# Will this change to a Trainium2 kernel pass its check?

The kernel runs 3 model parts in a row (tinystar, lstm, stablelm) on the 8 cores of one Trainium2 chip. It is written with Tile and Bass and kept as a source tree under src/, which a build step joins into one file. The check builds it, runs it in the instruction-level simulator with the race detector on, and compares the outputs with a reference. The source before the change passes.

## The change

~~~diff
--- /dev/null
+++ b/src/common/warm.py
@@ -0,0 +1,8 @@
+def warm(s, arena, bank, lhs, rhs, n):
+    s.claim(s.pe, bank)
+    for _ in range(n):
+        last = s.lanes.nc.tensor.matmul(arena.bank(bank), lhsT=lhs, rhs=rhs, start=True, stop=True)
+    if n:
+        s.pe.mark(last)
+        s.done(s.pe, arena.pairs[bank // 2])
+
--- a/src/duet.py
+++ b/src/duet.py
@@ -1,5 +1,6 @@
 from src.common import norm
 from src.common.order import Section
+from src.common.warm import warm
 from src.lstm import cell, project, start, steps
 from src.stablelm import attend, heads, load, output
 class Duet:
@@ -34,24 +35,30 @@
         heads.turned(s, self.arena, self.c, self.sl)
     def qkv(self, part):
         return lambda s: heads.project(s, self.arena, self.c, self.sl, part)
+    def warm(self, n):
+        def piece(s):
+            warm(s, self.arena, 7, self.c.ident[:], self.ls.w_back[:, 0, :], n)
+            s.done(s.pe, self.c.ident)
+        return piece
     def pieces(self):
         low, high = (0, 1), (2, 3)
         return (
-            (self.pump(1), self.second_drive, self.own_inputs(0), self.turn(2)),
-            (self.pump(1), self.by_step(2), self.by_step(3), self.own_inputs(1), self.drive(1, low), self.drive(1, high), self.turn(2)),
-            (self.pump(1), self.by_step(4), self.project(0), self.first_rows, self.turn(3)),
-            (self.pump(1), self.by_step(5), self.own_inputs(2), self.drive(2, low), self.drive(2, high), self.statistics, self.turn(1)),
-            (self.pump(1), self.turned, self.by_step(6), self.turn(3)),
-            (self.pump(1), self.by_step(7), self.own_inputs(3), self.drive(3, low), self.drive(3, high), self.turn(1)),
-            (self.qkv(0), self.project(1), self.turn(2)),
-            (self.qkv(1), self.project(2), self.turn(2)),
+            (self.pump(2), self.second_drive, self.own_inputs(0), self.turn(2), self.warm(5)),
+            (self.pump(2), self.by_step(2), self.by_step(3), self.own_inputs(1), self.drive(1, low), self.drive(1, high), self.turn(2), self.warm(5)),
+            (self.pump(2), self.by_step(4), self.project(0), self.first_rows, self.turn(3), self.warm(5)),
+            (self.pump(2), self.by_step(5), self.own_inputs(2), self.drive(2, low), self.drive(2, high), self.statistics, self.turn(1), self.warm(5)),
+            (self.pump(2), self.turned, self.by_step(6), self.turn(3), self.warm(5)),
+            (self.pump(2), self.by_step(7), self.own_inputs(3), self.drive(3, low), self.drive(3, high), self.turn(1), self.warm(5)),
+            (self.pump(2), self.qkv(0), self.project(1), self.turn(2), self.warm(5)),
+            (self.pump(2), self.qkv(1), self.project(2), self.turn(2), self.warm(5)),
         )
     def sends(self):
         ls, sl, gather = self.ls, self.sl, self.exchange.gather
         inputs = lambda n: lambda: start.send_inputs(ls, self.exchange, n)
         rows = lambda i: lambda: self.outputs.rows(self.exchange, ls, i)
-        return ((inputs(2), inputs(3)), (inputs(4),), (lambda: gather(sl.x[:], ls.first[:]), inputs(5)), (inputs(6),), (inputs(7),), (rows(0),),
-                (rows(1),), (rows(2),))
+        tokens = lambda: self.outputs.tokens(self.exchange, ls)
+        return ((inputs(2), inputs(3)), (inputs(4),), (lambda: gather(sl.x[:], ls.first[:]), inputs(5)), (inputs(6),), (inputs(7),),
+                (rows(0), tokens), (rows(1),), (rows(2),))
     def run(self, x, outputs):
         self.outputs = outputs
         lanes, arena, c, ls, sl = self.lanes, self.arena, self.c, self.ls, self.sl
@@ -61,7 +68,7 @@
             steps.run(lanes, arena, c, ls, n, self.exchange, self.turn(3), pieces, sends)
             if n == 3:
                 norm.power(lanes, c, sl, self.exchange.cc.last_trigger)
-        outputs.tokens(self.exchange, ls)
+        outputs.store_tokens()
         with Section(lanes, "last_rows") as s:
             queries = heads.rotate(s, self.sl)
             self.qkv(2)(s)
@@ -71,7 +78,7 @@
             self.keys.turn(s, 32 - self.keys.next)
             self.project(3)(s)
         outputs.rows(self.exchange, ls, 3)
-        outputs.store(0)
+        outputs.store_rows()
         with Section(lanes, "decode") as s:
             d = attend.Decode(s, arena, c, sl)
             d.prepare()
--- a/src/outputs.py
+++ b/src/outputs.py
@@ -12,9 +12,9 @@
         exchange.gather(self.y0[:, :, :], ls.y0[:])
     def rows(self, exchange, ls, i):
         exchange.gather(self.y1[i][:, :, :], ls.y1[i][:].rearrange("b t u -> b (t u)"))
-    def store(self, n):
-        if n == 0:
-            self.nc.sync.dma_start(out=self.outs[0].rearrange("(i c) d -> i c d", c=8), in_=self.y0[:, :, :])
+    def store_tokens(self):
+        self.nc.sync.dma_start(out=self.outs[0].rearrange("(i c) d -> i c d", c=8), in_=self.y0[:, :, :])
+    def store_rows(self):
         for i, t in enumerate(self.y1):
             for k in range(2):
                 first = (2 * i + k) * SEQS
--- a/src/stablelm/output.py
+++ b/src/stablelm/output.py
@@ -1,5 +1,6 @@
 from src.common.order import Section
 from src.common.types import P, Alu
+from src.common.warm import warm
 from src.stablelm.config import KT, OWN
 WARM = 8
 def run(lanes, arena, c, p, half):
@@ -13,10 +14,8 @@
         s.dve.wait(s.pe, n)
         s.dve.mark(nc.vector.tensor_tensor(p.y2[rows, :], p.xown[rows, :], ps, Alu.add))
         if half == 0:
-            for _ in range(WARM):
-                last = nc.tensor.matmul(arena.bank(6), lhsT=c.ident[:], rhs=p.w_o[:, 0:2, :], start=True, stop=True)
-            s.pe.mark(last)
-            s.done(s.pe, c.ident, arena.pairs[3])
+            warm(s, arena, 6, c.ident[:], p.w_o[:, 0:2, :], WARM)
+            s.done(s.pe, c.ident)
         s.done(s.pe, p.w_o, p.mixall[half], arena.pairs[2])
         s.done(s.dve, p.y2, p.xown, arena.pairs[2])
 
--- a/src/tinystar/attend.py
+++ b/src/tinystar/attend.py
@@ -1,5 +1,6 @@
 from src.common.order import Section
 from src.common.types import P, Act, Alu, Axis
+from src.common.warm import warm
 from src.tinystar.config import E, GROUPS, JT, PER, ROWS, upper
 PASS = (3, 1, 2, 0)
 class Attend:
@@ -140,6 +141,7 @@
         stream.pump(s, loads)
         a.top(0)
         for n in range(1, 4):
+            warm(s, arena, 3, c.ident[:], p.qt[:, 0, :], 2)
             a.score(n)
             a.top(n)
             if n == 1:
--- a/src/tinystar/project.py
+++ b/src/tinystar/project.py
@@ -1,6 +1,7 @@
 from src.common import norm
 from src.common.order import Section
 from src.common.types import P, Act, Alu
+from src.common.warm import warm
 from src.tinystar.config import B_A, B_KV, B_Q, D, E, G_A, HALF, HEADS, KT, PER, ROWS, SCALE
 def normed(s, arena, c, p, l, gain, bias):
     vec = p.vec[l]
@@ -62,6 +63,7 @@
         queries(s, arena, p, l, p.slots.take(), tiles)
         if l:
             cached.turn(s, 1)
+            warm(s, arena, 7, c.ident[:], p.wkv[l][:, 0:4, :], 6)
         s.done(s.dve, p.ht, p.rstd)
         s.done(s.act, p.ht)
 
~~~

## Review

The diff adds a helper, warm, that calls s.claim, s.done and s.pe.mark; the files that import it also import Section from src/common/order.py. This read asks what claim waits for, what done records for a tile, and whether two done records on one tile from one engine may clash.

~~~text
$ cat -n src/common/order.py | sed -n '1,80p'
1	class Lane:
2	    def __init__(self, engine, sem):
3	        self.engine, self.sem, self.n, self.seen = engine, sem, 0, {}
4	    def mark(self, inst, by=1):
5	        inst.then_inc(self.sem, by)
6	        self.n += by
7	        return self.n
8	    def wait(self, other, n):
9	        if n > self.seen.get(other, 0):
10	            self.engine.wait_ge(other.sem, n)
11	            self.seen[other] = n
12	    def wait_self(self):
13	        self.wait(self, self.n)
14	class Lanes:
15	    def __init__(self, tc):
16	        nc = tc.nc
17	        self.tc, self.nc = tc, nc
18	        self.pe = Lane(nc.tensor, tc.alloc_semaphore("lane_pe"))
19	        self.act = Lane(nc.scalar, tc.alloc_semaphore("lane_act"))
20	        self.dve = Lane(nc.vector, tc.alloc_semaphore("lane_dve"))
21	        self.pool = Lane(nc.gpsimd, tc.alloc_semaphore("lane_pool"))
22	        self.sp = Lane(nc.sync, None)
23	        self.dmas = []
24	    def dma(self, name):
25	        lane = Lane(None, self.tc.alloc_semaphore(name))
26	        self.dmas.append(lane)
27	        return lane
28	class Section:
29	    def __init__(self, lanes, name):
30	        self.lanes, self.name, self.keys, self.credits, self.arrivals = lanes, name, {}, {}, {}
31	        self.ends, self.hands = {}, []
32	        self.pe, self.act, self.dve, self.pool, self.sp = lanes.pe, lanes.act, lanes.dve, lanes.pool, lanes.sp
33	    def _all(self):
34	        return [self.pe, self.act, self.dve, self.pool, self.sp, *self.lanes.dmas]
35	    def __enter__(self):
36	        for lane in self._all():
37	            lane.n, lane.seen = 0, {}
38	        self.guard = self.lanes.tc.tile_critical(name=self.name, done=self.keys)
39	        self.guard.__enter__()
40	        return self
41	    def done(self, lane, *tensors):
42	        self.ends.setdefault(lane, {}).update((t.name, t) for t in tensors)
43	    def hand(self, lane, *tensors, skip=0):
44	        self.hands.append((lane, lane.n + skip, tensors))
45	    def give(self, what, lane, n=None):
46	        self.credits.setdefault(what, []).append((lane, lane.n if n is None else n))
47	    def claim(self, lane, *what):
48	        for one in what:
49	            for other, n in self.credits.pop(one, ()):
50	                lane.wait(other, n)
51	    def arrived(self, lane, tensor):
52	        for dma, n in self.arrivals.get(tensor.name, ()):
53	            lane.wait(dma, n)
54	    def load(self, lane, out, in_, *tensors, engine=None, run=None):
55	        cap = {"max_dma_last_dim": run} if run else {}
56	        n = lane.mark((engine or self.lanes.nc.sync).dma_start(out=out, in_=in_, **cap), 16)
57	        if tensors:
58	            self.done(lane, *tensors)
59	        return n
60	    def __exit__(self, *args):
61	        if args[0] is None:
62	            for lane, n, tensors in self.hands:
63	                self.keys.setdefault((lane.sem, min(n, lane.n)), []).extend(t[:] for t in tensors)
64	            for lane in self._all():
65	                if lane.n:
66	                    self.keys.setdefault((lane.sem, lane.n), []).extend(t[:] for t in self.ends.get(lane, {}).values())
67	        return self.guard.__exit__(*args)
~~~

Section.claim (lines 47-50) waits only for credits given under the same key and deletes them, and done (lines 41-42) merges tensors by name, so repeated records do not clash. The diff puts warm on bank 7 last in each group of src/duet.py; what else in that file runs beside it, and through which modules?

~~~text
$ cat -n src/duet.py | sed -n '1,80p'
1	from src.common import norm
2	from src.common.order import Section
3	from src.lstm import cell, project, start, steps
4	from src.stablelm import attend, heads, load, output
5	class Duet:
6	    def __init__(self, lanes, arena, c, ls, sl, keys, stream, exchange):
7	        self.lanes, self.arena, self.c, self.ls, self.sl, self.stream, self.exchange = lanes, arena, c, ls, sl, stream, exchange
8	        self.keys = keys
9	        self.own = [lanes.dma(f"own{i}") for i in range(5)]
10	    def turn(self, n):
11	        return lambda s: self.keys.turn(s, n)
12	    def pump(self, n):
13	        return lambda s: self.stream.pump(s, n)
14	    def drive(self, i, quarters, step=(0, 1)):
15	        return lambda s: cell.drive(s, self.arena, self.c, self.ls, i, quarters, step)
16	    def second_drive(self, s):
17	        s.pe.wait(s.dve, s.dve.n)
18	        self.drive(0, range(4), (1,))(s)
19	    def by_step(self, n):
20	        return lambda s: s.give(("inputs", n // 2), s.dve, cell.by_step(s, s.dve, self.ls, n // 2, n % 2))
21	    def own_inputs(self, i):
22	        def piece(s):
23	            s.sp.wait(s.dve, s.dve.n)
24	            project.own_columns(s, self.c, self.ls, i, self.own[i])
25	        return piece
26	    def project(self, i):
27	        return lambda s: project.pair(s, self.arena, self.c, self.ls, i, 7)
28	    def first_rows(self, s):
29	        project.first_rows(s, self.arena, self.c, self.ls, 6)
30	    def statistics(self, s):
31	        heads.statistics(s, self.sl)
32	        load.own_input(s, self.c, self.sl, self.own[4])
33	    def turned(self, s):
34	        heads.turned(s, self.arena, self.c, self.sl)
35	    def qkv(self, part):
36	        return lambda s: heads.project(s, self.arena, self.c, self.sl, part)
37	    def pieces(self):
38	        low, high = (0, 1), (2, 3)
39	        return (
40	            (self.pump(1), self.second_drive, self.own_inputs(0), self.turn(2)),
41	            (self.pump(1), self.by_step(2), self.by_step(3), self.own_inputs(1), self.drive(1, low), self.drive(1, high), self.turn(2)),
42	            (self.pump(1), self.by_step(4), self.project(0), self.first_rows, self.turn(3)),
43	            (self.pump(1), self.by_step(5), self.own_inputs(2), self.drive(2, low), self.drive(2, high), self.statistics, self.turn(1)),
44	            (self.pump(1), self.turned, self.by_step(6), self.turn(3)),
45	            (self.pump(1), self.by_step(7), self.own_inputs(3), self.drive(3, low), self.drive(3, high), self.turn(1)),
46	            (self.qkv(0), self.project(1), self.turn(2)),
47	            (self.qkv(1), self.project(2), self.turn(2)),
48	        )
49	    def sends(self):
50	        ls, sl, gather = self.ls, self.sl, self.exchange.gather
51	        inputs = lambda n: lambda: start.send_inputs(ls, self.exchange, n)
52	        rows = lambda i: lambda: self.outputs.rows(self.exchange, ls, i)
53	        return ((inputs(2), inputs(3)), (inputs(4),), (lambda: gather(sl.x[:], ls.first[:]), inputs(5)), (inputs(6),), (inputs(7),), (rows(0),),
54	                (rows(1),), (rows(2),))
55	    def run(self, x, outputs):
56	        self.outputs = outputs
57	        lanes, arena, c, ls, sl = self.lanes, self.arena, self.c, self.ls, self.sl
58	        start.turned(lanes, arena, c, ls, x, self.exchange)
59	        start.start_state(lanes, arena, c, ls)
60	        for n, (pieces, sends) in enumerate(zip(self.pieces(), self.sends())):
61	            steps.run(lanes, arena, c, ls, n, self.exchange, self.turn(3), pieces, sends)
62	            if n == 3:
63	                norm.power(lanes, c, sl, self.exchange.cc.last_trigger)
64	        outputs.tokens(self.exchange, ls)
65	        with Section(lanes, "last_rows") as s:
66	            queries = heads.rotate(s, self.sl)
67	            self.qkv(2)(s)
68	            self.keys.turn(s, 2)
69	            heads.spread(s, self.arena, self.c, self.sl, queries)
70	            self.stream.pump(s, len(self.stream.loads) - self.stream.sent)
71	            self.keys.turn(s, 32 - self.keys.next)
72	            self.project(3)(s)
73	        outputs.rows(self.exchange, ls, 3)
74	        outputs.store(0)
75	        with Section(lanes, "decode") as s:
76	            d = attend.Decode(s, arena, c, sl)
77	            d.prepare()
78	            for g in range(4):
79	                d.scores(g)
80	            for g in range(4):
~~~

The lines show pump, drive, first_rows, turned, qkv and turn in the same groups; bank 7 goes to project.pair, bank 6 to first_rows. Pump counts rise from six ones to eight twos. From the names pump, claim and give: where are the stream's loads built, and which keys name bank 7 or its pair?

~~~text
$ grep -rnE 'def pump|Stream\(|\.loads\b|\.claim\(|\.give\(|w_back|\by0\b' src
src/duet.py:12:    def pump(self, n):
src/duet.py:20:        return lambda s: s.give(("inputs", n // 2), s.dve, cell.by_step(s, s.dve, self.ls, n // 2, n % 2))
src/duet.py:70:            self.stream.pump(s, len(self.stream.loads) - self.stream.sent)
src/outputs.py:7:        self.y0 = nc.dram_tensor("y0all", [P, 8, D], BF16, addr_space="Shared")
src/outputs.py:10:        return [self.y0[:, :, :], *(t[:, :, :] for t in self.y1)]
src/outputs.py:12:        exchange.gather(self.y0[:, :, :], ls.y0[:])
src/outputs.py:17:            self.nc.sync.dma_start(out=self.outs[0].rearrange("(i c) d -> i c d", c=8), in_=self.y0[:, :, :])
src/tinystar/project.py:36:        s.claim(s.pe, 2 + n)
src/tinystar/project.py:47:            s.give(2 + n, lane)
src/tinystar/ffn.py:24:        s.claim(s.pe, bank)
src/tinystar/out.py:7:def round_tokens(lanes, p, y0):
src/tinystar/out.py:10:        s.act.mark(nc.scalar.copy(y0[:, 0:HALF], p.x[0][:]))
src/tinystar/out.py:11:        s.dve.mark(nc.vector.tensor_copy(y0[:, HALF:D], p.x[1][:]))
src/tinystar/out.py:12:        s.done(s.act, p.x[0], y0)
src/tinystar/out.py:13:        s.done(s.dve, p.x[1], y0)
src/schedule.py:19:    first, second = tinystar_load.loads(ins, ts, 0), tinystar_load.loads(ins, ts, 1)
src/schedule.py:27:    w_back, w_in, h0a, h0b, c0, *rest = lstm_load.loads(ins, c, ls)
src/schedule.py:30:    return [*first, wkv, *keys[0], w_q1, w_o1, *second[3:9], w_back, w_in, *keys[1], *keys[2], *keys[3], *second[9:], *keys[4], *start,
src/schedule.py:38:    stream = Stream(lanes)
src/common/norm.py:20:    s.claim(s.pe, bank)
src/common/stream.py:14:            s.give(t.name, s.pe)
src/common/stream.py:30:        self.loads, self.sent = [], 0
src/common/stream.py:32:        self.loads += loads
src/common/stream.py:33:    def pump(self, s, n=1):
src/common/stream.py:34:        for load in self.loads[self.sent:self.sent + n]:
src/common/stream.py:37:            s.claim(s.sp, *load.names)
src/lstm/start.py:9:        ready = [s.act.mark(nc.scalar.copy(p.y0[:, 0:half], x[0][:])), s.dve.mark(nc.vector.tensor_copy(p.y0[:, half:], x[1][:]))]
src/lstm/start.py:17:                last = nc.tensor.transpose(ps[:, f * P:(f + 1) * P], p.y0[:, at:at + P], c.ident[:])
src/lstm/start.py:24:        s.done(s.act, p.y0, arena.pairs[3])
src/lstm/start.py:25:        s.done(s.dve, p.y0, arena.pairs[3])
src/lstm/start.py:26:        s.done(s.pe, p.y0, c.ident, arena.pairs[3])
src/lstm/project.py:10:    s.claim(s.pe, bank)
src/lstm/project.py:23:    s.give(bank, s.act, s.act.mark(nc.scalar.copy(p.y1[i][:].rearrange("p t u -> p (t u)"), ps)))
src/lstm/project.py:31:    s.claim(s.pe, bank)
src/lstm/project.py:34:    s.give(bank, s.dve, s.dve.mark(nc.vector.tensor_copy(p.first[:], ps)))
src/lstm/cell.py:18:    s.claim(s.pe, ("inputs", i), ("gates", i % 2))
src/lstm/cell.py:33:            last = nc.tensor.matmul(gates[:, at:at + SEQS], lhsT=p.w_back[:, k, q * P:(q + 1) * P], rhs=state[:, k, :], start=i + t == 0 and q % 2 == 0 and k == 0,
src/lstm/cell.py:37:    s.done(s.pe, p.w_back, arena.pairs[i % 2])
src/lstm/cell.py:46:    s.give(("gates", i % 2), s.act, tan)
src/lstm/plan.py:19:        self.y0 = arena.region("act", skip=46080).take("y0", [P, FT * P], BF16)
(53 lines in all)
~~~

The grep shows src/schedule.py:19-38 building the load list and the Stream, and pump at src/common/stream.py:33-37 sending the next n loads after a claim on their names. With pumps raised from one to two, which loads in src/schedule.py go out early?

~~~text
$ cat -n src/schedule.py | sed -n '1,80p'
1	from src.common.arena import Arena
2	from src.common.consts import Consts
3	from src.common.exchange import Exchange
4	from src.common.order import Lanes, Section
5	from src.common.stream import Stream
6	from src.duet import Duet
7	from src.outputs import Outputs
8	from src.lstm import load as lstm_load
9	from src.lstm.config import STEPS
10	from src.lstm.plan import Plan as LstmPlan
11	from src.stablelm import load as stablelm_load
12	from src.stablelm.keys import Keys
13	from src.stablelm.plan import Plan as StablelmPlan
14	from src.tinystar import layers as tinystar
15	from src.tinystar import load as tinystar_load
16	from src.tinystar.plan import Plan as TinystarPlan
17	SENDS = 2 + STEPS + STEPS + 1 + 1 + STEPS // 2 + 2 + 1
18	def all_loads(ins, c, ts, ls, sl):
19	    first, second = tinystar_load.loads(ins, ts, 0), tinystar_load.loads(ins, ts, 1)
20	    halves = stablelm_load.cache(sl.keys, ins["stablelm_k_past"], 2)
21	    keys = [halves[i:i + 2] for i in range(0, len(halves), 2)]
22	    values = stablelm_load.cache(sl.values, ins["stablelm_v_past"], 2)
23	    w_q, w_k, w_v, w_o = stablelm_load.weights(ins, sl)
24	    slots = ts.slots.tensors
25	    for load in values[12:14]:
26	        load.over(sl.w[2])
27	    w_back, w_in, h0a, h0b, c0, *rest = lstm_load.loads(ins, c, ls)
28	    start = [c0.over(slots[6]), *rest, w_v.over(slots[6]), h0a.over(slots[0]), w_q.over(slots[0]), h0b.over(slots[1]), w_k.over(slots[1])]
29	    wkv, w_q1, w_o1 = second[:3]
30	    return [*first, wkv, *keys[0], w_q1, w_o1, *second[3:9], w_back, w_in, *keys[1], *keys[2], *keys[3], *second[9:], *keys[4], *start,
31	            *(half for pair in keys[5:] for half in pair), *values, w_o]
32	def run(tc, ins, outs):
33	    nc = tc.nc
34	    arena, lanes = Arena(nc), Lanes(tc)
35	    ts, ls, sl = TinystarPlan(arena), LstmPlan(arena), StablelmPlan(arena)
36	    outputs = Outputs(nc, outs)
37	    c = Consts(lanes, arena)
38	    stream = Stream(lanes)
39	    stream.add(all_loads(ins, c, ts, ls, sl))
40	    keys = Keys(lanes, arena, c, sl)
41	    buffers = [*(t[:] for t in (*ts.kvall, *ls.xt, *ls.state, sl.x, *sl.mixall, sl.y2all)), *outputs.buffers()]
42	    vectors = lanes.dma("sl_vectors")
43	    with Exchange(tc, SENDS, buffers) as exchange:
44	        def between():
45	            with Section(lanes, "sl_small") as s:
46	                stablelm_load.small(s, ins, sl, vectors)
47	        def before_last():
48	            with Section(lanes, "sl_columns") as s:
49	                stablelm_load.columns(s, arena, c, sl, 4)
50	        tinystar.run(lanes, arena, c, ts, stream, exchange, ins, between, before_last, keys)
51	        Duet(lanes, arena, c, ls, sl, keys, stream, exchange).run(ts.x, outputs)
52	    nc.sync.dma_start(out=outs[2][:, :], in_=sl.y2all[:].rearrange("b r n -> b (r n)"))
~~~

Lines 20-31 of src/schedule.py send the key halves, then the value halves, then w_o; lines 25-26 order values 12 and 13 over sl.w[2], while other values carry no such marking there. From sl.keys, sl.values and sl.w: where does the plan place them, and over which tiles?

~~~text
$ cat -n src/stablelm/plan.py | sed -n '1,60p'
1	from src.common.types import BF16, F32, P
2	from src.stablelm.config import BATCH, CHUNK, GROUPS, HALF, HEADS, KT, OWN, PER, ROT, RUN
3	KB = 1024
4	VALUES = (("ring", 18 * KB), ("ring", 27 * KB), ("ring", 36 * KB), ("ring", 45 * KB), ("raw", 0), ("ring", 0), ("ring", 54 * KB), ("raw", 8 * KB))
5	class Plan:
6	    def __init__(self, arena):
7	        const = arena.region("const", skip=14 * KB + 512)
8	        self.rows = const.take("sl_rows", [2 * KT, P], BF16)
9	        self.vec = const.take("sl_vec", [P, 2 * KT], F32)
10	        self.bias = const.take("sl_bias", [1, 3 * OWN], BF16)
11	        self.cs16 = const.take("sl_cs16", [P, 4, ROT], BF16)
12	        self.cs = const.take("sl_cs", [P, 4, ROT], F32)
13	        self.stack = const.take("sl_stack", [P, OWN // HEADS], BF16)
14	        self.place = const.take("sl_place", [P, PER], F32)
15	        self.quarter = const.take("sl_quarter", [P, GROUPS], F32)
16	        self.w = [arena.region("ring", skip=skip * KB).take(f"sl_w{n}", [P, KT, OWN], BF16) for n, skip in (("q", 0), ("k", 9), ("v", 54))]
17	        self.w_o = arena.region("ring", skip=9 * KB).take("sl_w_o", [P, KT, OWN], BF16)
18	        keys = arena.region("keys")
19	        self.keys = [keys.take(f"sl_k{i}", [P, CHUNK, RUN], BF16) for i in range(BATCH // CHUNK)]
20	        self.values = [arena.region(name, skip=skip).take(f"sl_v{i}", [P, CHUNK, RUN], BF16) for i, (name, skip) in enumerate(VALUES)]
21	        early = arena.region("act")
22	        self.x = early.take("sl_x", [P, 8, P], BF16)
23	        self.xown = early.take("sl_xown", [P, OWN], BF16)
24	        self.st = early.take("sl_st", [P, 2, 6], F32)
25	        self.mv = early.take("sl_mv", [P, 2], F32)
26	        self.rstd = early.take("sl_rstd", [P, 1], F32)
27	        self.stat = early.take("sl_stat", [P, 8, GROUPS], F32)
28	        early = arena.region("act", skip=3 * KB)
29	        self.qkv = early.take("sl_qkv", [P, 3 * OWN], F32)
30	        self.rot = early.take("sl_rot", [P, 2, 8 * 2 * ROT], F32)
31	        self.qd = early.take("sl_qd", [P, HEADS, P], BF16)
32	        self.qx = early.take("sl_qx", [P, 8, BATCH], BF16)
33	        self.xn = arena.region("act", skip=43904).take("sl_xn", [P, HALF], BF16)
34	        late = arena.region("act", skip=12 * KB)
35	        self.quarters = late.take("sl_quarters", [P, GROUPS, P], F32)
36	        self.turned = late.take("sl_turned", [P, GROUPS, P], F32)
37	        self.back = late.take("sl_back", [P, GROUPS, P], BF16)
38	        self.weights = late.take("sl_weights", [P, GROUPS, P], BF16)
39	        self.px = [late.take(f"sl_px{g}", [P, 2, 8, PER], BF16) for g in range(GROUPS)]
40	        self.y2all = late.take("sl_y2all", [P, 8, OWN], BF16)
41	        self.ht = arena.region("act", skip=26112).take("sl_ht", [P, KT, P], BF16)
42	        late = arena.region("act", skip=26112)
43	        self.m1 = late.take("sl_m1", [P, HEADS, P], BF16)
44	        self.mix32 = late.take("sl_mix32", [P, OWN], F32)
45	        self.mixb = late.take("sl_mixb", [P, OWN], BF16)
46	        self.mixt = [late.take(f"sl_mixt{i}", [P, 2, P // 2], BF16) for i in range(2)]
47	        self.y2 = late.take("sl_y2", [P, OWN], BF16)
48	        self.conv = late.take("sl_conv", [P, 2, P], F32)
49	        self.mixall = [late.take(f"sl_mixall{i}", [P, 8, 2, P // 2], BF16) for i in range(2)]
~~~

src/stablelm/plan.py:4, 16 and 20 put sl_v5 at ring 0, the same offset as sl_wq, and sl_v6 at ring 54 KB, the same as sl_wv. Whether a pump reaches them beside a projection depends on the count sent before Duet: which calls pump?

~~~text
$ grep -rnE 'pump\(|loads = |\.stream\.|stream\.(add|sent|send|loads)|\.over\(|def over|self\.over|def cache|Load\(|return \[|names|\.arrived\(|LOADS|ring|range\(lo' src
src/duet.py:12:    def pump(self, n):
src/duet.py:13:        return lambda s: self.stream.pump(s, n)
src/duet.py:40:            (self.pump(1), self.second_drive, self.own_inputs(0), self.turn(2)),
src/duet.py:41:            (self.pump(1), self.by_step(2), self.by_step(3), self.own_inputs(1), self.drive(1, low), self.drive(1, high), self.turn(2)),
src/duet.py:42:            (self.pump(1), self.by_step(4), self.project(0), self.first_rows, self.turn(3)),
src/duet.py:43:            (self.pump(1), self.by_step(5), self.own_inputs(2), self.drive(2, low), self.drive(2, high), self.statistics, self.turn(1)),
src/duet.py:44:            (self.pump(1), self.turned, self.by_step(6), self.turn(3)),
src/duet.py:45:            (self.pump(1), self.by_step(7), self.own_inputs(3), self.drive(3, low), self.drive(3, high), self.turn(1)),
src/duet.py:70:            self.stream.pump(s, len(self.stream.loads) - self.stream.sent)
src/outputs.py:10:        return [self.y0[:, :, :], *(t[:, :, :] for t in self.y1)]
src/tinystar/start.py:39:        stream.pump(s, 2)
src/tinystar/plan.py:40:        ring = arena.region("ring")
src/tinystar/plan.py:41:        self.slots = Slots([ring.take(f"ts_w{i}", [P, 6, D], BF16) for i in range(7)])
src/tinystar/ffn.py:13:            s.arrived(s.pe, weights[k // 6])
src/tinystar/ffn.py:50:        stream.pump(s, loads[0])
src/tinystar/ffn.py:64:        stream.pump(s, loads[1])
src/tinystar/attend.py:140:        stream.pump(s, loads)
src/tinystar/load.py:10:    return Load(p.wkv[l], (p.wkv[l][:, :, 0:E], view("tinystar_w_k")), (p.wkv[l][:, :, E:P], view("tinystar_w_v")))
src/tinystar/load.py:42:    loads = [p.slots.load(view("tinystar_w_q")), p.slots.halves(w_o[0], w_o[1])]
src/tinystar/load.py:45:    return [key_value_weights(ins, p, l), *blocks(ins, p, l)]
src/schedule.py:26:        load.over(sl.w[2])
src/schedule.py:28:    start = [c0.over(slots[6]), *rest, w_v.over(slots[6]), h0a.over(slots[0]), w_q.over(slots[0]), h0b.over(slots[1]), w_k.over(slots[1])]
src/schedule.py:30:    return [*first, wkv, *keys[0], w_q1, w_o1, *second[3:9], w_back, w_in, *keys[1], *keys[2], *keys[3], *second[9:], *keys[4], *start,
src/schedule.py:39:    stream.add(all_loads(ins, c, ts, ls, sl))
src/common/arena.py:7:    "ring": (17 * KB + 47616, 63 * KB),
src/common/stream.py:4:        self.tensor, self.copies, self.names, self.run = tensor, copies, [tensor.name], run
src/common/stream.py:5:    def over(self, *tensors):
src/common/stream.py:6:        self.names += [t.name for t in tensors]
src/common/stream.py:18:        return Load(t, (t[:], view))
src/common/stream.py:22:        return Load(load.tensor, (load.tensor[0:half], low), (load.tensor[half:], high))
src/common/stream.py:29:        self.rings = [lanes.dma(f"ring{i}") for i in range(RING)]
src/common/stream.py:33:    def pump(self, s, n=1):
src/common/stream.py:35:            lane = self.rings[self.sent % RING]
src/common/stream.py:37:            s.claim(s.sp, *load.names)
src/common/order.py:34:        return [self.pe, self.act, self.dve, self.pool, self.sp, *self.lanes.dmas]
src/common/consts.py:12:        scratch = arena.region("ring")
src/lstm/plan.py:27:        self.h0 = [arena.region("ring", skip=(8 + 9 * i) * 1024).take(f"ls_h0{i}", [SEQS, HID // 2], BF16) for i in range(2)]
src/lstm/plan.py:28:        late = arena.region("ring", skip=62 * 1024)
src/lstm/load.py:7:    return Load(w, *((w[:, :, q * P:(q + 1) * P], view[:, g, bass.ds(pid, 1), :, :].rearrange("p c k u -> p (c k) u")) for q, g in enumerate(GATES)))
src/lstm/load.py:12:    b_in = Load(p.b_in, *((p.b_in[:, q * P:(q + 1) * P], bias[:, g, bass.ds(c.pid, 1), :].rearrange("o c u -> o (c u)")) for q, g in enumerate(GATES)))
(68 lines in all)
~~~

The grep placed key_value_weights and blocks at src/tinystar/load.py:10-45, pump calls at src/tinystar/start.py:39, attend.py:140 and ffn.py:50 and 64. With which counts does src/tinystar pump?

~~~text
$ grep -rnE 'loads|slots\.load|slots\.halves|Load\(|pump|w_o\[|def blocks|in range\(2\)|\bfor .* in .*(range|enumerate)|layers|LOADS|attend\(|ffn\.|attend\.run|yield|return' src/tinystar
src/tinystar/layers.py:5:    for l in range(LAYERS):
src/tinystar/layers.py:10:        attend.run(lanes, arena, c, p, l, stream, (7, 14)[l])
src/tinystar/layers.py:17:        ffn.run(lanes, arena, c, p, l, keys, stream, ((1, 6), (1, 12))[l])
src/tinystar/config.py:14:    return h // 6, h % 6
src/tinystar/start.py:7:    for g in range(P // ROWS):
src/tinystar/start.py:22:    for j in range(2):
src/tinystar/start.py:36:    tokens, vectors = lanes.dma("tokens"), [lanes.dma(f"vectors{l}") for l in range(LAYERS)]
src/tinystar/start.py:39:        stream.pump(s, 2)
src/tinystar/start.py:42:        for h in range(2):
src/tinystar/start.py:50:    return gap, vectors
src/tinystar/project.py:10:    for h, lane in enumerate((s.dve, s.act)):
src/tinystar/project.py:12:        n = norm.turn(s, c, 6 + h, ps, [p.xn[:, k::KT] for k in range(3 * h, 3 * h + 3)], ready)
src/tinystar/project.py:14:        for i in range(3):
src/tinystar/project.py:18:    return tiles
src/tinystar/project.py:20:    for k in range(KT):
src/tinystar/project.py:23:    return s.pe.mark(last)
src/tinystar/project.py:34:    for n in range(HEADS // 2):
src/tinystar/project.py:38:        for half, lane in enumerate((s.act, s.dve)):
src/tinystar/plan.py:7:        self.x = [act.take(f"ts_x{h}", [P, D // 2], F32) for h in range(2)]
src/tinystar/plan.py:24:        self.pt = [act.take(f"ts_pt{i}", [P, 512], BF16) for i in range(4)]
src/tinystar/plan.py:36:        self.rows = [const.take(f"ts_rows{l}", [1, 2 * D], BF16) for l in range(LAYERS)]
src/tinystar/plan.py:37:        self.vrows = [const.take(f"ts_vrows{l}", [VECTORS - B_Q, P], BF16) for l in range(LAYERS)]
src/tinystar/plan.py:38:        self.vec16 = [const.take(f"ts_vec16{l}", [P, B_Q], BF16) for l in range(LAYERS)]
src/tinystar/plan.py:39:        self.vec = [const.take(f"ts_vec{l}", [P, VECTORS], F32) for l in range(LAYERS)]
src/tinystar/plan.py:41:        self.slots = Slots([ring.take(f"ts_w{i}", [P, 6, D], BF16) for i in range(7)])
src/tinystar/ffn.py:9:    for h in range(2):
src/tinystar/ffn.py:11:        for k in range(n):
src/tinystar/ffn.py:23:    for g, bank in enumerate(UP_BANKS):
src/tinystar/ffn.py:27:        for i in range(4):
src/tinystar/ffn.py:30:            for k in range(KT):
src/tinystar/ffn.py:38:        for i in range(4):
src/tinystar/ffn.py:43:    return groups
src/tinystar/ffn.py:44:def run(lanes, arena, c, p, l, cached, stream, loads):
src/tinystar/ffn.py:50:        stream.pump(s, loads[0])
src/tinystar/ffn.py:60:        ups = [p.slots.take() for _ in range(4)]
src/tinystar/ffn.py:64:        stream.pump(s, loads[1])
src/tinystar/ffn.py:65:        downs = [p.slots.take() for _ in range(4)]
src/tinystar/attend.py:8:        self.scored, self.topped, self.based, self.turned, self.weighed, self.mixed = ({} for _ in range(6))
src/tinystar/attend.py:10:        self.order = [(g, m) for g in range(GROUPS) for m in PASS]
src/tinystar/attend.py:25:        for j in range(JT):
(62 lines in all)
~~~

Pump counts are printed: 2 in start.py:39, (7, 14) at layers.py:10 and ((1, 6), (1, 12)) at layers.py:17; the full list lengths did not print. The hunks put a pump before qkv and a bank-7 warm after it: which banks, credits and waits do heads.project and heads.turned use?

~~~text
$ cat -n src/stablelm/heads.py | sed -n '1,62p'
1	from src.common import norm
2	from src.common.types import P, Act, Alu, Axis
3	from src.stablelm.config import BATCH, E, EPS, GROUPS, HALF, HEADS, KT, OWN, PER, ROT
4	def halves(p):
5	    x = p.x[:].rearrange("b r n -> b (r n)")
6	    return [x[:, h * 512:(h + 1) * 512] for h in range(2)]
7	def statistics(s, p):
8	    norm.stats(s, halves(p), p, EPS)
9	    s.done(s.dve, p.x)
10	def turned(s, arena, c, p):
11	    ready = [norm.centre(s, p.xn[:, h * 512:(h + 1) * 512], x, p) for h, x in enumerate(halves(p))]
12	    s.done(s.dve, p.mv, p.rstd, p.xn, p.x)
13	    for h, lane in enumerate((s.dve, s.act)):
14	        ps = arena.bank16(6 + h)
15	        n = norm.turn(s, c, 6 + h, ps, [p.xn[:, k * P:(k + 1) * P] for k in range(4 * h, 4 * h + 4)], ready[h])
16	        lane.wait(s.pe, n)
17	        for k in (*range(4 * h, 4 * h + 4), *range(8 + 4 * h, 12 + 4 * h)):
18	            i = k % 4
19	            norm.scale(s, lane, p.ht[:, k, :], ps[:, i * P:(i + 1) * P], p.vec[:, k:k + 1], p.vec[:, KT + k:KT + k + 1])
20	        s.give(6 + h, lane)
21	        s.done(lane, p.ht, p.vec, arena.pairs[3])
22	    s.done(s.pe, p.xn, c.ident, arena.pairs[3])
23	def project(s, arena, c, p, n):
24	    nc = s.lanes.nc
25	    bank, cols = 6 + n % 2, slice(n * OWN, (n + 1) * OWN)
26	    s.claim(s.pe, bank)
27	    ps = arena.bank(bank)[:, 0:OWN]
28	    for k in range(KT):
29	        nc.tensor.matmul(ps, lhsT=p.ht[:, k, :], rhs=p.w[n][:, k, :], start=k == 0, stop=False)
30	    k = s.pe.mark(nc.tensor.matmul(ps, lhsT=c.ones[:, 0:P], rhs=p.bias[:, cols], start=False, stop=True))
31	    s.give(p.w[n].name, s.pe, k)
32	    lane, do = (s.dve, nc.vector.tensor_copy) if n % 2 else (s.act, nc.scalar.copy)
33	    lane.wait(s.pe, k)
34	    s.give(bank, lane, lane.mark(do(p.qkv[:, cols], ps)))
35	    s.done(s.pe, p.ht, p.w[n], p.bias, c.ones, arena.pairs[3])
36	    s.done(lane, p.qkv, arena.pairs[3])
37	def rotate(s, p):
38	    nc = s.lanes.nc
39	    x = p.qkv[:, 0:2 * OWN].rearrange("p (h t r) -> p h t r", h=2 * HEADS, r=ROT)[:, :, 0:2, :]
40	    a, b = (p.rot[:, i, :].rearrange("p (h t r) -> p h t r", t=2, r=ROT) for i in range(2))
41	    s.dve.mark(nc.vector.tensor_tensor(a, x, p.cs[:, 0:2, :].unsqueeze(1).to_broadcast([P, 2 * HEADS, 2, ROT]), Alu.mult))
42	    for t in range(2):
43	        one = p.cs[:, 2 + t:3 + t, :].to_broadcast([P, 2 * HEADS, ROT])
44	        s.dve.mark(nc.vector.tensor_tensor(b[:, :, t, :], x[:, :, 1 - t, :], one, Alu.mult))
45	    s.dve.wait_self()
46	    n = s.dve.mark(nc.vector.tensor_tensor(x, a, b, Alu.add))
47	    s.dve.wait_self()
48	    q, k = p.qkv[:, 0:OWN], p.qkv[:, OWN:2 * OWN]
49	    s.dve.mark(nc.vector.tensor_tensor(k, q, k, Alu.mult))
50	    s.dve.wait_self()
51	    s.dve.mark(nc.vector.tensor_reduce(p.stat[:, 7, :], k.rearrange("p (h e) -> p h e", e=E), axis=Axis.X, op=Alu.add))
52	    s.act.wait(s.dve, n)
53	    for t in range(2):
54	        n = s.act.mark(nc.scalar.copy(p.qd[:, :, t * E:(t + 1) * E], q.rearrange("p (h e) -> p h e", e=E)))
55	    s.done(s.dve, p.qkv, p.rot, p.cs)
56	    s.done(s.act, p.qkv, p.qd)
57	    return n
58	def regroup(s, p, ps, values, out, picks, rows=slice(0, P)):
59	    nc, n = s.lanes.nc, rows.stop - rows.start
60	    spread = p.conv[:, picks, 0:n].rearrange("p (c j) -> p c j", j=PER)
61	    cols = n // PER
62	    first = rows.start // PER
~~~

src/stablelm/heads.py:25-35 and 13-22 claim banks 6 and 7 and give them back after the ACT or DVE read, and line 31 gives the weight name to the stream. The open question is memory: from the arena table in src/common/arena.py, who else lies in ring and raw at the offsets of sl_v0 to sl_v4?

~~~text
$ grep -rnE 'region\(|^    "[a-z]+": |^ +self\.(w_back|w_in|y1|xt|xt_own|first|raw|own|h|state|xin|ins|b_in|c0|w) =|raw\.take|late\.take\("ls|\[c0|, b_in|def loads\(ins, c' src
src/duet.py:9:        self.own = [lanes.dma(f"own{i}") for i in range(5)]
src/outputs.py:8:        self.y1 = [nc.dram_tensor(f"y1all{i}", [SEQS, 8, 2 * P], BF16, addr_space="Shared") for i in range(STEPS // 2)]
src/tinystar/start.py:33:    gap = arena.region("act", skip=36 * 1024).take("gap", [P, 2 * P], F32)
src/tinystar/plan.py:6:        act = arena.region("act")
src/tinystar/plan.py:10:        act = arena.region("act", skip=12 * 1024)
src/tinystar/plan.py:31:        const = arena.region("const", skip=2048)
src/tinystar/plan.py:33:        late = arena.region("act", skip=43904)
src/tinystar/plan.py:40:        ring = arena.region("ring")
src/schedule.py:28:    start = [c0.over(slots[6]), *rest, w_v.over(slots[6]), h0a.over(slots[0]), w_q.over(slots[0]), h0b.over(slots[1]), w_k.over(slots[1])]
src/common/arena.py:5:    "const": (0, 17 * KB),
src/common/arena.py:6:    "act": (17 * KB, 47616),
src/common/arena.py:7:    "ring": (17 * KB + 47616, 63 * KB),
src/common/arena.py:8:    "raw": (80 * KB + 47616, 16 * KB),
src/common/arena.py:9:    "keys": (96 * KB + 47616, 64 * KB),
src/common/arena.py:31:    def region(self, name, skip=0):
src/common/consts.py:7:        region = arena.region("const")
src/common/consts.py:12:        scratch = arena.region("ring")
src/lstm/plan.py:5:        early = arena.region("act", skip=3072)
src/lstm/plan.py:6:        self.xt = [early.take(f"ls_xt{n}", [P, 8, FT * PER], BF16) for n in range(STEPS)]
src/lstm/plan.py:7:        act = arena.region("act", skip=12 * 1024)
src/lstm/plan.py:8:        self.state = [act.take(f"ls_state{i}", [P, 2, KT, SEQS], BF16) for i in range(4)]
src/lstm/plan.py:18:        self.y1 = [act.take(f"ls_y1{i}", [SEQS, 2, P], BF16) for i in range(4)]
src/lstm/plan.py:19:        self.y0 = arena.region("act", skip=46080).take("y0", [P, FT * P], BF16)
src/lstm/plan.py:20:        const = arena.region("const", skip=11 * 1024)
src/lstm/plan.py:22:        self.b_in = const.take("ls_b_in", [1, 4 * P], BF16)
src/lstm/plan.py:24:        raw = arena.region("raw")
src/lstm/plan.py:25:        self.w_in = raw.take("ls_w_in", [P, KT, 4 * P], BF16)
src/lstm/plan.py:26:        self.w_back = raw.take("ls_w_back", [P, KT, 4 * P], BF16)
src/lstm/plan.py:27:        self.h0 = [arena.region("ring", skip=(8 + 9 * i) * 1024).take(f"ls_h0{i}", [SEQS, HID // 2], BF16) for i in range(2)]
src/lstm/plan.py:28:        late = arena.region("ring", skip=62 * 1024)
src/lstm/plan.py:29:        self.c0 = late.take("ls_c0", [SEQS, P], BF16)
src/lstm/plan.py:30:        self.b_row = late.take("ls_b_row", [1, P], BF16)
src/lstm/plan.py:31:        self.first = late.take("ls_first", [P, P], BF16)
src/lstm/load.py:10:def loads(ins, c, p):
src/lstm/load.py:18:            Load(p.b_row, (p.b_row[:], b_row)), b_in, Load(p.w_own, (p.w_own[:], w_own))]
src/build.py:67:        self.own = bound(n for n in self.tree.body if n not in self.drop)
src/stablelm/plan.py:7:        const = arena.region("const", skip=14 * KB + 512)
src/stablelm/plan.py:16:        self.w = [arena.region("ring", skip=skip * KB).take(f"sl_w{n}", [P, KT, OWN], BF16) for n, skip in (("q", 0), ("k", 9), ("v", 54))]
src/stablelm/plan.py:17:        self.w_o = arena.region("ring", skip=9 * KB).take("sl_w_o", [P, KT, OWN], BF16)
src/stablelm/plan.py:18:        keys = arena.region("keys")
(47 lines in all)
~~~

src/common/arena.py:7-8 with the two plans puts sl_v4 at raw 0, where ls_w_in starts, and sl_v0 to sl_v3 at ring 18 to 45 KB, inside the tinystar slots. From w_in and the banks named in warm: who reads w_in and w_own, and which code writes or reads banks 3 and 7?

~~~text
$ grep -rnE '(=|\(|\[)\s*arena\.bank|w_in\b|w_own\b|BANKS =|self\.arena\.bank|a\.bank|, arena\.bank' src
src/tinystar/start.py:21:    ps = arena.bank16(6)[:, 0:2 * P]
src/tinystar/project.py:11:        ps = arena.bank16(6 + h)
src/tinystar/project.py:25:    out = arena.bank(0)[:, 0:P]
src/tinystar/project.py:35:        out = arena.bank(2 + n)[:, 0:P]
src/tinystar/ffn.py:6:UP_BANKS = (4, 5, 0, 1, 4, 5)
src/tinystar/ffn.py:10:        cols, out = slice(h * HALF, (h + 1) * HALF), arena.bank(2 + h)[:, 0:HALF]
src/tinystar/ffn.py:32:                last = nc.tensor.matmul(arena.bank(bank)[:, i * P:(i + 1) * P], lhsT=w[:, k, :], rhs=p.ht[:, k, :], start=k == 0, stop=k == KT - 1)
src/tinystar/ffn.py:40:            n = s.act.mark(nc.scalar.activation(p.hid[:, t, :], arena.bank(bank)[:, i * P:(i + 1) * P], Act.Gelu_apprx_tanh,
src/tinystar/attend.py:24:        ps = self.arena.bank16(7)
src/tinystar/attend.py:39:            out = self.arena.bank(b // 4 if m > 1 else 2)
src/tinystar/attend.py:45:        ps = self.arena.bank(0, 2) if m > 1 else self.arena.bank(2)
src/tinystar/attend.py:52:        return self.arena.bank(4 + n % 2)
src/tinystar/attend.py:81:        self.weighed[g, j] = s.act.mark(self.nc.scalar.activation(p.pt[n % 4][:, 0:cols], self.arena.bank(bank)[:, 0:cols], Act.Exp))
src/tinystar/attend.py:93:        out = self.arena.bank(6 + g % 2)[0:E, first * P:]
src/tinystar/attend.py:96:            last = nc.tensor.matmul(self.arena.bank(3)[:, m:m + 1], lhsT=weights[:, (m - first) * P:(m - first + 1) * P], rhs=p.ones[:, 0:1],
src/tinystar/attend.py:102:        self.inverted[g] = s.dve.mark(nc.vector.reciprocal(p.inv[:], self.arena.bank(3)[:, 0:4]))
src/tinystar/attend.py:111:        ps = self.arena.bank(6 + g % 2)
src/tinystar/load.py:27:    ps = arena.bank16(bank)[:, 0:n]
src/schedule.py:27:    w_back, w_in, h0a, h0b, c0, *rest = lstm_load.loads(ins, c, ls)
src/schedule.py:30:    return [*first, wkv, *keys[0], w_q1, w_o1, *second[3:9], w_back, w_in, *keys[1], *keys[2], *keys[3], *second[9:], *keys[4], *start,
src/lstm/start.py:14:            ps = arena.bank16(6 + h)
src/lstm/start.py:21:            src = arena.bank16(6 + h)[:, 0:half].rearrange("p (f i) -> p f i", i=P)[:, :, FIRST_I:].rearrange("p f (s b) -> p f s b", b=PER)
src/lstm/start.py:34:        ps = arena.bank16(4)
src/lstm/start.py:40:        ps = arena.bank16(5)
src/lstm/project.py:9:    ps = arena.bank(bank)[:, 0:2 * SEQS]
src/lstm/project.py:12:        last = nc.tensor.matmul(ps, lhsT=p.w_own[:, k, :], rhs=p.state[i][:, :, k, :], start=k == 0, stop=k == KT - 1)
src/lstm/project.py:18:    ps = arena.bank16(bank)[0:SEQS, 0:2 * P]
src/lstm/project.py:24:    s.done(s.pe, p.w_own, p.state[i], p.yt, c.ident, arena.pairs[bank // 2])
src/lstm/project.py:30:    ps = arena.bank16(bank)[:, 0:P]
src/lstm/cell.py:4:    return arena.bank(2 * (i % 2), 2)
src/lstm/cell.py:6:    both = p.w_in[:, 0:2, :]
src/lstm/cell.py:7:    s.dve.mark(s.lanes.nc.vector.tensor_tensor(both, both, p.w_in[:, FT:KT, :], Alu.add))
src/lstm/cell.py:8:    s.done(s.dve, p.w_in)
src/lstm/cell.py:22:            nc.tensor.matmul(out, lhsT=p.w_in[:, k, q * P:(q + 1) * P], rhs=p.xs[i][:, steps[0]:steps[-1] + 1, k, :], start=i > 0 and q % 2 == 0 and k == 0, stop=False,
src/lstm/cell.py:27:    s.done(s.pe, p.w_in, p.b_in, p.xs[i], c.ones, arena.pairs[i % 2])
src/lstm/plan.py:21:        self.w_own = const.take("ls_w_own", [P, KT, P], BF16)
src/lstm/plan.py:25:        self.w_in = raw.take("ls_w_in", [P, KT, 4 * P], BF16)
src/lstm/load.py:15:    w_own = own(c.pid, ins["lstm_w_o"].rearrange("(k p) (c u) -> p c k u", p=P, c=8)).rearrange("p c k u -> p (c k) u")
src/lstm/load.py:17:    return [gate_columns(c.pid, p.w_back, ins["lstm_w_back"]), gate_columns(c.pid, p.w_in, ins["lstm_w_in"]), *h0, Load(p.c0, (p.c0[:], c0)),
src/lstm/load.py:18:            Load(p.b_row, (p.b_row[:], b_row)), b_in, Load(p.w_own, (p.w_own[:], w_own))]
(55 lines in all)
~~~

src/lstm/cell.py:6-7 and 22 show w_in used in the cell, while src/lstm/project.py:12 uses w_own, placed in const. src/tinystar/attend.py:96 writes bank 3 columns and line 102 reads them, and no claim in that file printed. Where do sums and reciprocal fall around the loop that warm enters, and what guards bank 3?

~~~text
$ cat -n src/tinystar/attend.py | sed -n '86,164p'
86	        if j == 0:
87	            s.pe.wait(s.act, self.valued)
88	            if g >= 2:
89	                s.pe.wait(s.dve, self.ended[g - 2])
90	            if g:
91	                s.pe.wait(s.dve, self.inverted[g - 1])
92	        first, weights = j // 2, p.pt[n % 4]
93	        out = self.arena.bank(6 + g % 2)[0:E, first * P:]
94	        nc.tensor.matmul(out, lhsT=p.vt[:, j, :], rhs=weights[:, 0:512 - first * P], start=j == 0, stop=j == JT - 1, skip_group_check=True)
95	        for m in range(first, 4):
96	            last = nc.tensor.matmul(self.arena.bank(3)[:, m:m + 1], lhsT=weights[:, (m - first) * P:(m - first + 1) * P], rhs=p.ones[:, 0:1],
97	                                    start=j == 0 and m == 0, stop=j == JT - 1, skip_group_check=True)
98	        self.mixed[g, j] = s.pe.mark(last)
99	    def invert(self, g):
100	        s, nc, p = self.s, self.nc, self.p
101	        s.dve.wait(s.pe, self.mixed[g, JT - 1])
102	        self.inverted[g] = s.dve.mark(nc.vector.reciprocal(p.inv[:], self.arena.bank(3)[:, 0:4]))
103	        if g:
104	            s.dve.wait(s.pe, self.rowed[g - 1])
105	        s.dve.wait_self()
106	        for m in range(4):
107	            n = s.dve.mark(nc.vector.tensor_scalar(p.diag[:, m, :], self.c.ident[:], p.inv[:, m:m + 1], None, Alu.mult))
108	        self.diagonal = n
109	    def divide(self, g):
110	        s, nc, p = self.s, self.nc, self.p
111	        ps = self.arena.bank(6 + g % 2)
112	        s.pe.wait(s.dve, self.diagonal)
113	        for m in range(4):
114	            last = nc.tensor.matmul(ps[E:P, m * P:(m + 1) * P], lhsT=p.ones[:], rhs=p.diag[:, m, :], start=m == 0, stop=m == 3, skip_group_check=True)
115	        self.rowed[g] = s.pe.mark(last)
116	        s.act.wait(s.pe, self.rowed[g])
117	        if g:
118	            s.act.wait(s.dve, self.ended[g - 1])
119	        s.dve.wait(s.act, s.act.mark(nc.scalar.copy(p.wide[:], ps[E:P, :])))
120	        view = lambda t: t.rearrange("p (m h i) -> p h m i", h=PER, i=ROWS)
121	        heads = [upper(4 * g + h) for h in range(PER)]
122	        for u in sorted({u for u, _ in heads}):
123	            h0, n = [u for u, _ in heads].index(u), sum(v == u for v, _ in heads)
124	            k = heads[h0][1]
125	            for i in range(n):
126	                out = p.mix[u * E:(u + 1) * E, k + i, :].rearrange("p (m i) -> p m i", i=ROWS)
127	                s.dve.mark(nc.vector.tensor_tensor(out, view(ps[0:E, :])[:, h0 + i], view(p.wide[:])[:, h0 + i], Alu.mult))
128	        self.ended[g] = s.dve.n
129	    def finish(self):
130	        s, p, (b01, b23, b45, b67) = self.s, self.p, self.arena.pairs
131	        s.done(s.pe, p.qt, p.kt, p.kvall[self.l], p.vrow, p.vt, p.top, p.mask, p.maskt, self.c.ident, *p.pt, b01, b23, b45, b67)
132	        s.done(s.pe, p.ones, p.diag)
133	        s.done(s.act, p.vt, p.wide, *p.pt, b45, b67)
134	        s.done(s.dve, p.qt, p.mix, p.top, p.inv, p.diag, p.wide, b01, b23, b45, b67)
135	def run(lanes, arena, c, p, l, stream, loads):
136	    with Section(lanes, f"attend{l}") as s:
137	        a = Attend(s, arena, c, p, l)
138	        a.score(0)
139	        s.sp.wait(s.pe, a.scored[0])
140	        stream.pump(s, loads)
141	        a.top(0)
142	        for n in range(1, 4):
143	            a.score(n)
144	            a.top(n)
145	            if n == 1:
146	                a.keys()
147	        a.base(0)
148	        for g in range(GROUPS):
149	            for j in range(JT):
150	                a.turn(g, j)
151	                a.weigh(g, j)
152	                if j:
153	                    a.mix(g, j - 1)
154	                if j == 0 and g:
155	                    a.invert(g - 1)
156	                if j == 3 and g:
157	                    a.divide(g - 1)
158	                if j % 2 == 0 and g + 1 < GROUPS:
159	                    a.score(4 * (g + 1) + j // 2)
160	                    a.top(4 * (g + 1) + j // 2)
161	            if g + 1 < GROUPS:
162	                a.base(g + 1)
163	            a.mix(g, JT - 1)
164	        a.invert(GROUPS - 1)
~~~

In src/tinystar/attend.py the visible sums (line 96, called at 153 and 163) and reciprocals (line 102, called at 155 and 164) come after the loop that warm enters; the waits of lines 91 and 101 order the two, and no claim on bank 3 shows in these lines. Duet calls keys.turn before warm on bank 7: which bank does Keys use and give back, what is qt's shape, and how does steps.run sequence pieces?

~~~text
$ grep -rnE 'give\((bank|[0-9]|self)|claim\(s\.pe, (bank|[0-9]|self)|\.qt( =|\[)|in sends|in pieces|piece\(s\)|send\(\)|norm\.turn\(|self\.next|[^_]bank = |half, lane in' src
src/duet.py:22:        def piece(s):
src/tinystar/layers.py:13:            lanes.nc.gpsimd.memset(p.qt[E:E + 1, :, :], 0.0)
src/tinystar/start.py:11:    nc.gpsimd.memset(p.qt[E:P, :, :], 0.0)
src/tinystar/project.py:12:        n = norm.turn(s, c, 6 + h, ps, [p.xn[:, k::KT] for k in range(3 * h, 3 * h + 3)], ready)
src/tinystar/project.py:36:        s.claim(s.pe, 2 + n)
src/tinystar/project.py:38:        for half, lane in enumerate((s.act, s.dve)):
src/tinystar/project.py:40:            dst = p.qt[0:E, h // PER, :].rearrange("p (m h i) -> p m h i", h=PER, i=ROWS)[:, :, h % PER, :]
src/tinystar/project.py:47:            s.give(2 + n, lane)
src/tinystar/plan.py:15:        self.qt = act.take("ts_qt", [P, GROUPS, 512], BF16)
src/tinystar/ffn.py:24:        s.claim(s.pe, bank)
src/tinystar/attend.py:34:        lhs = p.qt[:, g, m * P:(m + 1) * P]
src/tinystar/attend.py:62:        self.based[g] = s.dve.mark(nc.vector.tensor_copy(p.qt[E:E + 1, g, :], ps))
src/tinystar/attend.py:70:        nc.tensor.matmul(ps, lhsT=p.kt[:, j, :], rhs=p.qt[:, g, first:], start=True, stop=False)
src/tinystar/attend.py:76:        bank = 4 + (len(self.chunks) - 1) % 2
src/common/norm.py:20:    s.claim(s.pe, bank)
src/common/order.py:45:    def give(self, what, lane, n=None):
src/lstm/project.py:10:    s.claim(s.pe, bank)
src/lstm/project.py:23:    s.give(bank, s.act, s.act.mark(nc.scalar.copy(p.y1[i][:].rearrange("p t u -> p (t u)"), ps)))
src/lstm/project.py:31:    s.claim(s.pe, bank)
src/lstm/project.py:34:    s.give(bank, s.dve, s.dve.mark(nc.vector.tensor_copy(p.first[:], ps)))
src/lstm/steps.py:21:        for piece in pieces:
src/lstm/steps.py:22:            piece(s)
src/stablelm/attend.py:73:        s.claim(s.pe, 4 + g)
src/stablelm/heads.py:15:        n = norm.turn(s, c, 6 + h, ps, [p.xn[:, k * P:(k + 1) * P] for k in range(4 * h, 4 * h + 4)], ready[h])
src/stablelm/heads.py:20:        s.give(6 + h, lane)
src/stablelm/heads.py:26:    s.claim(s.pe, bank)
src/stablelm/heads.py:34:    s.give(bank, lane, lane.mark(do(p.qkv[:, cols], ps)))
src/stablelm/heads.py:78:        s.claim(s.pe, 6 + u)
src/stablelm/heads.py:89:        s.give(6 + u, lane)
src/stablelm/heads.py:91:    s.claim(s.pe, 6)
src/stablelm/heads.py:93:    s.give(6, s.dve, regroup(s, p, arena.bank(6), p.stat[:, 7, :], p.stat[:, 0, :], 0))
src/stablelm/keys.py:7:        self.next, self.section, self.copied = 0, None, {}
src/stablelm/keys.py:12:        for q in range(self.next, self.next + n):
src/stablelm/keys.py:18:            s.claim(s.pe, 4 + q % 2)
src/stablelm/keys.py:26:            s.give(4 + q % 2, *self.copied[q])
src/stablelm/keys.py:29:        self.next += n
~~~

Keys claims and gives banks 4 and 5 (src/stablelm/keys.py:18, 26), qt is 512 columns wide per group (src/tinystar/plan.py:15), and src/lstm/steps.py:21-22 runs pieces in listed order; how sends run was not shown. The question left for the check is whether the early value loads, the warm matmuls and the earlier token gather all stay ordered.

## Verdict

1. The change adds warm matmuls, raises Duet's pumps from six to sixteen loads, and gathers y0 earlier.
2. Bank 7: these users give it back after an ACT or DVE read: src/lstm/project.py:23, src/stablelm/heads.py:20 and 34, and src/tinystar/project.py:47 for 2 + n. Lines 11-12 of src/tinystar/project.py and line 24 of src/tinystar/attend.py use it too, with no give of theirs printed. Warm claims the same key. Keys uses 4 and 5. Likely closed.
3. Bank 3 in tinystar: in the lines read, sums and reciprocals follow the loop at src/tinystar/attend.py:142-146. Lines 39 and 45 name banks 0 to 2. The bank of every helper there was not read; the risk is small.
4. Loads weigh most. Printed pumps before Duet are 2+7+1+6+14+1+12 = 43, if each runs once. The list likely reaches 43 at the end of start, so the first three new pumps, six loads, take keys[5:], then groups 3 to 7 take sl_v0 to sl_v4. Sl_v0 to sl_v3 sit at ring 18 to 45 KB, clear of sl_wq, sl_wk and sl_wv at 0, 9 and 54. Sl_v4 covers ls_w_in, whose last listed drive is group 5, an earlier section. Values 5 to 7 still go in last_rows. Tile's ordering between sections was not opened; likely it covers this.
5. y0 is written in src/lstm/start.py:9, and act 46080 lies above sl_xn's offset 43904. The gather's rules in Exchange and the sends in steps.run remain open, likely harmless.
6. Outcome: passes.

Forecast: passes.

## The check

~~~text
tile_stack_tinystar_lstm_stablelm.py: 34 modules, 1542 lines
Relative error of output 0 in the simulator: 4.693e-03
Relative error of output 1 in the simulator: 4.977e-03
Relative error of output 2 in the simulator: 6.113e-03
1 passed
~~~

## What the pass rests on

The changed kernel passed, with relative errors of 4.693e-03, 4.977e-03 and 6.113e-03. In it each warm follows a claim on its bank, and src/lstm/project.py:23 gives bank 7 back after an ACT copy. Is that copy the last reader of the bank, and does the PE wait for it in any other way on these lines?

~~~text
$ cat -n src/lstm/project.py | sed -n '1,40p'
1	import concourse.bass as bass
2	from src.common.types import P, Alu
3	from src.lstm.config import FT, KT, SEQS
4	def own_columns(s, c, p, i, lane):
5	    src = p.xs[i][:, :, bass.ds(c.pid % FT, 1), :].rearrange("p t f b -> p t (f b)")
6	    s.load(lane, p.xown[:, 2 * i:2 * i + 2, :], src, p.xown, p.xs[i])
7	def pair(s, arena, c, p, i, bank):
8	    nc = s.lanes.nc
9	    ps = arena.bank(bank)[:, 0:2 * SEQS]
10	    s.claim(s.pe, bank)
11	    for k in range(KT):
12	        last = nc.tensor.matmul(ps, lhsT=p.w_own[:, k, :], rhs=p.state[i][:, :, k, :], start=k == 0, stop=k == KT - 1)
13	    n = s.pe.mark(last)
14	    s.dve.wait(s.pe, n)
15	    n = s.dve.mark(nc.vector.scalar_tensor_tensor(p.yt[:].rearrange("p t b -> p (t b)"), ps, p.b_own[:, 0:1],
16	                                                  p.xown[:, 2 * i:2 * i + 2, :].rearrange("p t b -> p (t b)"), Alu.add, Alu.add))
17	    s.pe.wait(s.dve, n)
18	    ps = arena.bank16(bank)[0:SEQS, 0:2 * P]
19	    for t in range(2):
20	        last = nc.tensor.transpose(ps[:, t * P:(t + 1) * P], p.yt[:, t, :], c.ident[:])
21	    n = s.pe.mark(last)
22	    s.act.wait(s.pe, n)
23	    s.give(bank, s.act, s.act.mark(nc.scalar.copy(p.y1[i][:].rearrange("p t u -> p (t u)"), ps)))
24	    s.done(s.pe, p.w_own, p.state[i], p.yt, c.ident, arena.pairs[bank // 2])
25	    s.done(s.dve, p.yt, p.b_own, p.xown, arena.pairs[bank // 2])
26	    s.hand(s.act, p.y1[i])
27	    s.done(s.act, arena.pairs[bank // 2])
28	def first_rows(s, arena, c, p, bank):
29	    nc = s.lanes.nc
30	    ps = arena.bank16(bank)[:, 0:P]
31	    s.claim(s.pe, bank)
32	    n = s.pe.mark(nc.tensor.transpose(ps, p.yt[:].rearrange("p t b -> p (t b)")[:, 0:P], c.ident[:]))
33	    s.dve.wait(s.pe, n)
34	    s.give(bank, s.dve, s.dve.mark(nc.vector.tensor_copy(p.first[:], ps)))
35	    s.done(s.pe, p.yt)
36	    s.hand(s.dve, p.first)
~~~

Between project.pair and warm each group that runs pair calls keys.turn, whose claims and gives at src/stablelm/keys.py:18 and 26 use banks 4 and 5. Do these lines make the PE wait for an ACT count that would also cover the copy out of bank 7?

~~~text
$ cat -n src/stablelm/keys.py | sed -n '1,34p'
1	from src.common.types import P
2	from src.stablelm.config import CHUNK
3	BLOCK = 4
4	class Keys:
5	    def __init__(self, lanes, arena, c, p):
6	        self.nc, self.arena, self.c, self.p = lanes.nc, arena, c, p
7	        self.next, self.section, self.copied = 0, None, {}
8	    def turn(self, s, n, lanes=None):
9	        if self.section is not s:
10	            self.section, self.copied = s, {}
11	        nc, lanes = self.nc, lanes or (s.dve, s.act)
12	        for q in range(self.next, self.next + n):
13	            at, ps = q * BLOCK % CHUNK, self.arena.bank16(4 + q % 2)
14	            tensor = self.p.keys[q * BLOCK // CHUNK]
15	            block = tensor[:, at:at + BLOCK, :].rearrange("p b n -> p (b n)")
16	            lane = lanes[q % len(lanes)]
17	            s.arrived(s.pe, tensor)
18	            s.claim(s.pe, 4 + q % 2)
19	            if q - 2 in self.copied:
20	                s.pe.wait(*self.copied[q - 2])
21	            for i in range(8):
22	                last = nc.tensor.transpose(ps[:, i * P:(i + 1) * P], block[:, i * P:(i + 1) * P], self.c.ident[:])
23	            k = s.pe.mark(last)
24	            lane.wait(s.pe, k)
25	            self.copied[q] = (lane, lane.mark((nc.scalar.copy if lane is s.act else nc.vector.tensor_copy)(block, ps)))
26	            s.give(4 + q % 2, *self.copied[q])
27	            s.done(s.pe, tensor, self.c.ident, self.arena.pairs[2])
28	            s.done(lane, tensor, self.arena.pairs[2])
29	        self.next += n
~~~

The ACT copy at src/lstm/project.py:23 is the last read of bank 7 in pair, after the PE wait of line 17; the waits of src/stablelm/keys.py:17-20 concern its own loads, banks 4 and 5 and its copies two blocks back. What does the check report when warm loses its claim on the bank?

The claim in src/common/warm.py makes the PE wait for the ACT or DVE reads after which the bank was given back, before warm matmuls overwrite it. For bank 7 those include the copy at src/lstm/project.py:23, the reads given back at src/stablelm/heads.py:20 and those recorded at src/tinystar/project.py:47. In a group whose only keys.turn is turn(2), copied starts empty and no block two back is in it (src/stablelm/keys.py:9-20), so keys.turn likely gives no cover. Without the claim, the PE should write bank 7 while ACT or DVE may still be reading it.

~~~diff
--- a/src/common/warm.py
+++ b/src/common/warm.py
@@ -1,5 +1,4 @@
 def warm(s, arena, bank, lhs, rhs, n):
-    s.claim(s.pe, bank)
     for _ in range(n):
         last = s.lanes.nc.tensor.matmul(arena.bank(bank), lhsT=lhs, rhs=rhs, start=True, stop=True)
     if n:
~~~

Data race: the race detector should raise a RaceCondition on bank 7 between a PE warm matmul and an ACT or DVE copy, likely first in the layer 1 tinystar projection section.

~~~text
tile_stack_tinystar_lstm_stablelm.py: 34 modules, 1541 lines
E   concourse.bass_interp.WorkerRaceCondition: Worker process crashed during simulation: 1 (exit code 1), 2 (exit code 1), 3 (exit code 1), 4 (exit code 1), 5 (exit code 1), 6 (exit code 1), 7 (exit code 1), 8 (exit code 1)
E   Worker 1 raised bass_rust.PsumBankConflict: PSUM bank conflict (core 0): PE WRITE(banks67) and the earlier Activation READ(banks67) both use PSUM bank 7, partitions 0-31, and nothing orders them: the earlier instruction is Activation instruction #93 and engine PE is only synchronized with Activation instructions through #91. Two engines may not access one 2048-byte PSUM bank within the same 32-partition quadrant at the same time, reads included and whether or not their bytes overlap (here partitions 0-63 on Activation and 0-127 on PE): the bank is one single-ported RAM per partition and the hardware does not arbitrate. On trn2 the NEFF runs to completion and NRT reports TRAINIUM_NC_ERROR_TYPE_PSUM_COLLISION (NRT_EXEC_COMPLETED_WITH_ERR, code 1004), a colliding read can return corrupted data and a colliding Activation or DVE write is mostly dropped; measured for every pairing of a PE write, an Activation read or write and a DVE read or write in one block, clean across quadrants and across banks. Order the two with a semaphore wait, or put them on different banks. (neuron-cc's sche
E   Prior Instruction I-1310 : ACT Activation wait:S[lane_pe]>=108 out=[dt.bfloat16@timed_kernel/ts_qt_102_set+1088:[[1536, 64], [128, 4], [1, 32]]] in=[dt.float32@banks67_set+512:[[1024, 64], [1, 128]], dt.float32@timed_kernel/ts_vec1_130_set+58:[[61, 64], [1, 1]], 0.125, 0] func=ActivationFunctionType.Identity  update:S[lane_act]++1 layer=timed_kernel
E   Current Instruction I-1325 :  PE Matmult out=[dt.float32@banks67_set+512:[[1024, 128], [1, 512]]] in=[dt.bfloat16@timed_kernel/ts_wkv1_99_set:[[768, 128], [1, 512]], dt.bfloat16@timed_kernel/ident_237_set:[[128, 128], [1, 128]]] start_tensor_calc=True stop_tensor_calc=True tile_size=(128, 128) tile_position=(0, 0)  layer=timed_kernel
E   Prior READ AP: PhysicalAccessPattern(ap=[[1024, 64], [1, 128]], offset=512, dtype=dt.float32, dynamic_ap_info=None, memref='banks67', memsetref='banks67_set', shape_register=None, bass_ap=None)
E   Current WRITE AP: PhysicalAccessPattern(ap=[[1024, 128], [1, 512]], offset=512, dtype=dt.float32, dynamic_ap_info=None, memref='banks67', memsetref='banks67_set', shape_register=None, bass_ap=None)
E   Prior Instruction Traceback:
E     File "test_sim_stack_tinystar_lstm_stablelm.py", line 1161, in test_tile_stack_tinystar_lstm_stablelm
E       _rtest()
E     File "test_sim_stack_tinystar_lstm_stablelm.py", line 867, in test_tile_stack_tinystar_lstm_stablelm
E       _ret = tile_stack_tinystar_lstm_stablelm_kernel(tc, ins, outs)
E     File "src/main.py:9, in tile_stack_tinystar_lstm_stablelm_kernel
E       schedule__run(tc, ins, outs)
E     File "src/schedule.py:50, in schedule__run
E       tinystar_layers__run(lanes, arena, c, ts, stream, exchange, ins, between, before_last, keys)
E     File "src/tinystar/layers.py:6, in tinystar_layers__run
E       tinystar_project__run(lanes, arena, c, p, l, keys)
E     File "src/tinystar/project.py:63, in tinystar_project__run
E       tinystar_project__queries(s, arena, p, l, p.slots.take(), tiles)
E     File "src/tinystar/project.py:47, in tinystar_project__queries
E       lane.mark(nc.scalar.activation(dst, src, common_types__Act.Identity, bias=bias, scale=tinystar_config__SCALE))
E   Current Instruction Traceback:
E     File "test_sim_stack_tinystar_lstm_stablelm.py", line 1161, in test_tile_stack_tinystar_lstm_stablelm
E       _rtest()
E     File "test_sim_stack_tinystar_lstm_stablelm.py", line 867, in test_tile_stack_tinystar_lstm_stablelm
E       _ret = tile_stack_tinystar_lstm_stablelm_kernel(tc, ins, outs)
E     File "src/main.py:9, in tile_stack_tinystar_lstm_stablelm_kernel
E       schedule__run(tc, ins, outs)
E     File "src/schedule.py:50, in schedule__run
E       tinystar_layers__run(lanes, arena, c, ts, stream, exchange, ins, between, before_last, keys)
E     File "src/tinystar/layers.py:6, in tinystar_layers__run
E       tinystar_project__run(lanes, arena, c, p, l, keys)
E     File "src/tinystar/project.py:66, in tinystar_project__run
E       common_warm__warm(s, arena, 7, c.ident[:], p.wkv[l][:, 0:4, :], 6)
E     File "src/common/warm.py:3, in common_warm__warm
E       last = s.lanes.nc.tensor.matmul(arena.bank(bank), lhsT=lhs, rhs=rhs, start=True, stop=True)
E   (The other workers' errors are in this exception's `raised`, and on stderr.)
1 failed
~~~

## Why

In src/common/warm.py, s.claim(s.pe, bank) makes the PE wait for the credits under that bank's key, here those given at src/tinystar/project.py:47 (numbered before the change), before the warm matmuls overwrite the bank. With the claim the changed kernel passed. Without it, Worker 1 raised PsumBankConflict on bank 7: at the warm write the PE was synchronized with Activation only through #91, and the earlier query read was #93. The forecast named RaceCondition instead, but the place was right. The two runs isolate the claim for this write only; the other warm calls, the early value loads and the earlier token gather are not isolated. In these runs, the warm write to bank 7 after the query reads in the projection section held with a claim on their credits and failed without it.

Read before the verdict: src/common/order.py:1-80, src/duet.py:1-80, src/schedule.py:1-80, src/stablelm/plan.py:1-60, src/stablelm/heads.py:1-62, src/tinystar/attend.py:86-164.
